# Will this change to a Trainium2 kernel pass its check?

The kernel runs 3 model parts in a row (tinyllama, hgrn, minicpm2) on the 8 cores of one Trainium2 chip. It is written with Tile and Bass and kept as a source tree under src/, which a build step joins into one file. The check builds it, runs it in the instruction-level simulator with the race detector on, and compares the outputs with a reference. The source before the change passes.

## The change

~~~diff
--- a/src/schedule.py
+++ b/src/schedule.py
@@ -17,13 +17,14 @@
             recurrence(cx, t, h)
             recurrence_feed_forward(cx, t, h)
         with cx.critical("decode_attention"):
-            decode_attention(cx, t, h, m)
-            arrived(cx, t.p.mixed, t.rows)
-        store(cx, outs[0], t.p.mixed)
+            decode_attention(cx, h, m)
+            arrived(cx, h.p.parts, h.rows)
+        store(cx, outs[1], h.p.parts)
         tc.no_sync_barrier()
         with cx.critical("decode_hidden"):
-            decode_hidden(cx, h, m)
-        store(cx, outs[1], h.p.parts)
+            decode_hidden(cx, t, m)
+            arrived(cx, t.p.mixed, [*t.rows, m.hall])
+        store(cx, outs[0], t.p.mixed)
         tc.no_sync_barrier()
         with cx.critical("decode_last"):
             m_ffn.ffn_out(cx, m)
@@ -92,10 +93,10 @@
     h_weights.bias(cx, h.p)
     m_weights.rotary(cx, m.p)
     run(ins[1])
+    run(ins[2])
     t.vectors.turn()
     h_weights.forget_bias(cx, h)
     m_weights.shape_rotary(cx, m.p)
-    run(ins[2])
     run(outs[0])
     h_gates.join_columns(cx, h)
     run(outs[1])
@@ -135,7 +136,7 @@
     run(ins[2])
     run(out(2, 0, "half0"))
     cx.stream.free("h_wd", cx.pe.now())
-def decode_attention(cx, t, h, m):
+def decode_attention(cx, h, m):
     keys = m_cache.turn_keys(cx, m)
     for _ in range(5):
         step(keys)
@@ -148,19 +149,18 @@
     run(keys)
     m_warm.warm_up(cx, m, 16)
     m_project.project(cx, m)
+    h_out.send_rows(cx, h, range(3), m.xall)
     m_warm.warm_up(cx, m, 4)
     m_scores.scores(cx, m)
     m_warm.warm_up(cx, m, 10)
     m_values.values(cx, m)
     m_warm.warm_up(cx, m, 16, "v3")
+def decode_hidden(cx, t, m):
     m_output.output(cx, m)
+    t_out.send_rows(cx, t, m.mixall)
     m_warm.warm_up(cx, m, 14, "v3")
-    t_out.send_rows(cx, t, m.mixall)
-    h_out.send_rows(cx, h, range(3))
-def decode_hidden(cx, h, m):
     m_ffn.ffn_in(cx, m)
     m_warm.warm_up(cx, m, 12, "wgu3")
-    arrived(cx, h.p.parts, [*h.rows, m.hall])
 def arrived(cx, tiles, marks):
     sp = cx.nc.sync
     cx.hold(sp, *marks)
--- a/src/states.py
+++ b/src/states.py
@@ -40,6 +40,6 @@
         *(gate(h.x1all, 0), h_wd),
         *(sent("x1_22"), k3, v3),
         *(sent("x3"), wo3, wgu3),
-        *(sent("mix3"), wd3),
+        *(sent("x13"), wd3),
     ]
 
~~~

## Review

The diff moves the stores, the row sends and the waits in src/schedule.py and renames one gate in src/states.py. This look opens src/schedule.py at the first hunk: which tiles, holds and critical sections surround the moved lines, and in which order do they stand?

~~~text
$ cat -n src/schedule.py | sed -n '1,80p'
1	from src.common.context import Context
2	from src.common.order import at_gap, pause, run, step, weave
3	from src.common.pipes import warm
4	from src.hgrn import ffn_in as h_in, ffn_out as h_out, gates as h_gates, output as h_output, weights as h_weights
5	from src.minicpm2 import cache as m_cache, entry as m_entry, ffn as m_ffn, output as m_output, project as m_project
6	from src.minicpm2 import scores as m_scores, values as m_values, warm as m_warm, weights as m_weights
7	from src.states import states
8	from src.tinyllama import attend as t_attend, entry as t_entry, ffn_in as t_in, ffn_out as t_out, output as t_output
9	from src.tinyllama import project as t_project, weights as t_weights
10	def build(tc, ins, outs):
11	    cx = Context(tc, ins, outs)
12	    with cx.stack:
13	        t, h, m = states(cx)
14	        with cx.critical("prompt"):
15	            prompt(cx, t, h, m)
16	        with cx.critical("recurrence"):
17	            recurrence(cx, t, h)
18	            recurrence_feed_forward(cx, t, h)
19	        with cx.critical("decode_attention"):
20	            decode_attention(cx, t, h, m)
21	            arrived(cx, t.p.mixed, t.rows)
22	        store(cx, outs[0], t.p.mixed)
23	        tc.no_sync_barrier()
24	        with cx.critical("decode_hidden"):
25	            decode_hidden(cx, h, m)
26	        store(cx, outs[1], h.p.parts)
27	        tc.no_sync_barrier()
28	        with cx.critical("decode_last"):
29	            m_ffn.ffn_out(cx, m)
30	            cx.exchange.finish()
31	            arrived(cx, [m.p.y2all], [m.y2all])
32	        cx.nc.sync.dma_start(out=outs[2][:, :], in_=flat(m.p.y2all))
33	def prompt(cx, t, h, m):
34	    three = range(3)
35	    projects, attends, outputs, x1s, ins, outs, t.ends = ([f(cx, t, i) for i in three] for f in (t_project.project, t_attend.attend, t_output.output, t_output.finish, t_in.ffn_in, t_out.ffn_out, t_out.finish))
36	    entries = [t_entry.entry(cx, t, i) for i in three]
37	    cx.stream.advance()
38	    t.vectors.clear()
39	    cx.consts.identity(t.gains.load, lambda: t_weights.rotary(cx, t.p, slice(0, 1)), cx.consts.load_mask)
40	    t.gains.turn()
41	    run(entries[0])
42	    t_weights.rotary(cx, t.p, slice(1, 3))
43	    cx.consts.load_own()
44	    cx.exchange.open()
45	    t.own.load()
46	    t_weights.own_columns(cx, t.p)
47	    x, here = cx.stream.get("x0")
48	    warm(cx, 8, x[:, 0:512], here)
49	    cx.stream.free("x0", *t.x_read[0], cx.pe.now())
50	    t_weights.shape_rotary(cx, t.p, slice(0, 1))
51	    step(projects[0], projects[0])
52	    cx.consts.shape_mask()
53	    keep_warm(cx, 9)
54	    run(projects[0])
55	    keep_warm(cx, 3)
56	    step(attends[0], entries[1], entries[1], attends[0])
57	    t_weights.shape_rotary(cx, t.p, slice(1, 3))
58	    keep_warm(cx, 2)
59	    step(projects[1], attends[0])
60	    run(entries[1])
61	    cx.stream.free("x1", *t.x_read[1])
62	    step(projects[1])
63	    run(attends[0])
64	    step(entries[2])
65	    keep_warm(cx, 3)
66	    run(outputs[0], projects[1])
67	    step(entries[2], projects[2], attends[1])
68	    run(entries[2])
69	    cx.stream.free("x2", *t.x_read[2])
70	    step(projects[2], attends[1])
71	    keep_warm(cx, 7, "wo")
72	    run(projects[2])
73	    keep_warm(cx, 2, "wo")
74	    step(attends[1])
75	    t.own.turn()
76	    keep_warm(cx, 4, "wo")
77	    step(attends[2])
78	    run(attends[1])
79	    keep_warm(cx, 3, "wo")
80	    run(outputs[1])
~~~

The lines showed the old order: hold on t.rows, store of mixed, barrier, hidden section, store of parts. This look reads on in src/schedule.py over the other hunks: what lies around run(ins[2]) and the sends?

~~~text
$ cat -n src/schedule.py | sed -n '81,160p'
81	    keep_warm(cx, 3, "wo")
82	    step(x1s[0], attends[2])
83	    keep_warm(cx, 3, "wo")
84	    run(x1s[0], attends[2], outputs[2])
85	    keep_warm(cx, 4, "w_gate")
86	    step(x1s[1])
87	    t_in.join_columns(cx, t)
88	    weave(ins[0], x1s[1], pause(5), x1s[2])
89	    step(ins[1])
90	    t_out.pad(cx, t)
91	    t.vectors.load(t.vectors.cleared)
92	    h_weights.bias(cx, h.p)
93	    m_weights.rotary(cx, m.p)
94	    run(ins[1])
95	    t.vectors.turn()
96	    h_weights.forget_bias(cx, h)
97	    m_weights.shape_rotary(cx, m.p)
98	    run(ins[2])
99	    run(outs[0])
100	    h_gates.join_columns(cx, h)
101	    run(outs[1])
102	    weave(outs[2], pause(1), t.ends[0])
103	    run(t.ends[1])
104	def keep_warm(cx, count, name="w_q"):
105	    w, here = cx.stream.get(name)
106	    warm(cx, count, w[:].rearrange("p k n -> p (k n)")[:, 0:512], here)
107	def recurrence(cx, t, h):
108	    three = range(3)
109	    h.glu_done, h.trail_free = t.glu_done, [t.down[2]]
110	    gates, h.x1s = ([f(cx, h, i) for i in three] for f in (h_gates.gates, h_output.finish))
111	    keep_warm(cx, 6, "yuf")
112	    step(gates[0])
113	    h_output.residual(cx, h, 0)
114	    h_output.residual(cx, h, 1)
115	    run(gates[0])
116	    h_output.send(cx, h, 0)
117	    step(t.ends[2])
118	    weave(gates[1], pause(5), t.ends[2])
119	    h.flow_free = t.y0[2]
120	    h_output.residual(cx, h, 2)
121	    h_output.send(cx, h, 1)
122	    keep_warm(cx, 6, "yuf")
123	    step(h.x1s[0])
124	    weave(gates[2], pause(1), h.x1s[0])
125	    h_output.send(cx, h, 2)
126	    keep_warm(cx, 6, "wo2")
127	def recurrence_feed_forward(cx, t, h):
128	    ins = [h_in.ffn_in(cx, h, i) for i in range(3)]
129	    out = lambda i, slot, *before: h_out.ffn_out(cx, h, i, slot, *cx.exchange.ends(*before))
130	    weave(ins[0], pause(1), h.x1s[1])
131	    step(h.x1s[2])
132	    weave(out(0, 0, "part"), h.x1s[2])
133	    run(ins[1])
134	    run(out(1, 1, "part"))
135	    run(ins[2])
136	    run(out(2, 0, "half0"))
137	    cx.stream.free("h_wd", cx.pe.now())
138	def decode_attention(cx, t, h, m):
139	    keys = m_cache.turn_keys(cx, m)
140	    for _ in range(5):
141	        step(keys)
142	    for i in (2, 0, 1):
143	        h_out.finish(cx, h, i)
144	    m.y1, m.early_free, m.hidden_free = h.y1[2], [h.x1[2]], cx.pe.now()
145	    m_entry.entry(cx, m)
146	    m_project.clear_queries(cx, m)
147	    m_ffn.shape_spread(cx, m)
148	    run(keys)
149	    m_warm.warm_up(cx, m, 16)
150	    m_project.project(cx, m)
151	    m_warm.warm_up(cx, m, 4)
152	    m_scores.scores(cx, m)
153	    m_warm.warm_up(cx, m, 10)
154	    m_values.values(cx, m)
155	    m_warm.warm_up(cx, m, 16, "v3")
156	    m_output.output(cx, m)
157	    m_warm.warm_up(cx, m, 14, "v3")
158	    t_out.send_rows(cx, t, m.mixall)
159	    h_out.send_rows(cx, h, range(3))
160	def decode_hidden(cx, h, m):
~~~

The lines before showed the sections but not the gates of the weight stream. This look opens src/states.py, where the diff renames the gate mix3 to x13: which names do the gates use, and what marks them?

~~~text
$ cat -n src/states.py | sed -n '1,60p'
1	from types import SimpleNamespace
2	from src.common.consts import Consts
3	from src.common.stream import Gate, Stream
4	from src.common.vectors import Vectors, own_rows
5	from src.hgrn import plan as h_plan, weights as h_weights
6	from src.minicpm2 import plan as m_plan, weights as m_weights
7	from src.tinyllama import output as t_output, plan as t_plan, weights as t_weights
8	def states(cx):
9	    t, h, m = SimpleNamespace(), SimpleNamespace(), SimpleNamespace()
10	    ti, hi, mi = cx.inputs("tinyllama"), cx.inputs("hgrn"), cx.inputs("minicpm2")
11	    cx.consts = Consts(cx)
12	    names, pieces = own_rows(h_weights.vectors(hi) + m_weights.vectors(mi))
13	    t.vectors = h.vectors = m.vectors = Vectors(cx, "late", names, pieces, cx.nc.gpsimd)
14	    t.own = Vectors(cx, "own_g", ["g", "g+"], t_weights.own_pieces(cx, ti), cx.nc.gpsimd, step=2, shuffle=t_output.own_order)
15	    t.gains = Vectors(cx, "gains", range(16), t_weights.gain_pieces(ti), cx.nc.scalar, step=16, area="parts", at=0)
16	    t.mixed, t.x1all, t.y0T, h.mixed, h.x1all, h.parts = {}, {}, {}, {}, {}, {}
17	    cx.stream = Stream(cx, order_of_loads(cx, t, h, ti, hi, mi))
18	    t.p = t_plan.plan(cx)
19	    h.p = h_plan.plan(cx, t.p)
20	    m.p = m_plan.plan(cx, h.p)
21	    for s, names in (
22	        (t, "x_read r hT projected turned v qkT p_read pT_read attended mixT x1 x1_turned hid parts down y0"),
23	        (h, "prepared s res clear x1 x1_turned hid y1"),
24	    ):
25	        for n in names.split():
26	            setattr(s, n, {})
27	    t.glu_done, t.next = None, h.p
28	    h.y0T, h.y0, h.trailed, h.done, h.gate_free = t.y0T, t.y0, [None, None], [None, None], [None, None]
29	    m.keys, h.rows, t.rows = {}, [], []
30	    return t, h, m
31	def order_of_loads(cx, t, h, ti, hi, mi):
32	    sent = lambda name: Gate(lambda: next(iter(cx.exchange.ends(name)), None))
33	    gate = lambda marks, i: Gate(lambda: marks.get(i))
34	    first, down = (lambda v: (v[:-3], v[-3:]))(t_weights.loads(cx, ti))
35	    yu_half, yuf, wo2, h_wgu, h_wd = h_weights.loads(hi)
36	    k3, wqkv3, v3, wo3, wgu3, wd3 = m_weights.loads(mi, lambda: t.x1.get(2))
37	    return [
38	        *first,
39	        *(gate(t.mixed, 2), yu_half, yuf, *down, wo2, h_wgu, wqkv3),
40	        *(gate(h.x1all, 0), h_wd),
41	        *(sent("x1_22"), k3, v3),
42	        *(sent("x3"), wo3, wgu3),
43	        *(sent("mix3"), wd3),
44	    ]
~~~

Two gates are built from marks (lines 39 and 40), three from exchange names: the lambda sent in src/states.py lines 32 and 43 asks cx.exchange.ends for mix3, which the diff turns into x13. This look asks of src: where are exchanges named, which functions send rows, and who reads mixall, xall, hall and rows?

~~~text
$ grep -rnE 'exchange\.|send_rows|mixall|\.xall|\.hall|\.rows|"(mix3|x13|x3)"|p\.parts|p\.mixed' src
src/states.py:29:    m.keys, h.rows, t.rows = {}, [], []
src/states.py:32:    sent = lambda name: Gate(lambda: next(iter(cx.exchange.ends(name)), None))
src/states.py:42:        *(sent("x3"), wo3, wgu3),
src/states.py:43:        *(sent("mix3"), wd3),
src/minicpm2/output.py:8:    x = p.mixall
src/minicpm2/output.py:10:    m = cx.pe.tick(chain(cx, bank.f[0:N, 0:OWN], [(x[:, k // GROUPS, N * (k % GROUPS) : N * (k % GROUPS) + N], w[:, k, :]) for k in range(8 * GROUPS)], {0: [*free, here, s.mixall]}))
src/minicpm2/output.py:18:    s.x1all = cx.exchange.gather("x13", p.xall[1][:], p.xm[1][:], end, stat)
src/minicpm2/values.py:34:    s.mixall = cx.exchange.gather("mix3", p.mixall[:], p.mix[:].rearrange("p g i c -> p (g i c)"), end)
src/minicpm2/project.py:4:from src.common.rows import join_halves
src/minicpm2/project.py:12:    x = p.xall[0]
src/minicpm2/project.py:13:    joined = join_halves(cx, x[:], N, N, s.xall)
src/minicpm2/project.py:14:    r = gathered_root(cx, p.cols[0:N, 0:3], x[:], 8, D, N, s.xall)
src/minicpm2/project.py:17:    m = cx.pe.tick(chain(cx, bank.f[0:N, 0:QKV], [(t, w[:, k, :]) for k, t in enumerate(operand(x))], {0: [*free, here, s.xall], 8: [joined]}))
src/minicpm2/plan.py:10:    p.xall = [tile("entry", f"xall3_{i}", [128, 8, 50], at=800 * i) for i in range(2)]
src/minicpm2/plan.py:11:    p.mixall = tile("entry", "mixall3", [64, 8, ROWS], at=1600)
src/minicpm2/plan.py:12:    p.hall = tile("entry", "hall3", [120, 8, 4 * N], at=2752)
src/minicpm2/plan.py:19:    p.mix = tile("early", "mix3", [64, GROUPS, PAIRS, 2])
src/minicpm2/weights.py:2:from src.common.rows import cut, paired, plain
src/minicpm2/ffn.py:4:from src.common.rows import join_halves
src/minicpm2/ffn.py:11:    x = p.xall[1]
src/minicpm2/ffn.py:34:    s.hall = cx.exchange.gather("hid3", p.hall[:], p.hT[:], end)
src/minicpm2/ffn.py:53:    m = cx.pe.tick(chain(cx, bank.f[0:N, 0:OWN], [(p.hall[:, k // FF_BLOCKS, N * (k % FF_BLOCKS) : N * (k % FF_BLOCKS) + N], w[:, k, :]) for k in range(8 * FF_BLOCKS)], {0: [*free, here, s.hall]}))
src/minicpm2/ffn.py:58:    s.y2all = cx.exchange.gather("y2", p.y2all[:], p.y2[:], end)
src/minicpm2/entry.py:24:    s.xall = cx.exchange.gather("x3", p.xall[0][:], p.xm[0][:], end, stat)
src/schedule.py:21:            arrived(cx, t.p.mixed, t.rows)
src/schedule.py:22:        store(cx, outs[0], t.p.mixed)
src/schedule.py:26:        store(cx, outs[1], h.p.parts)
src/schedule.py:30:            cx.exchange.finish()
src/schedule.py:44:    cx.exchange.open()
src/schedule.py:129:    out = lambda i, slot, *before: h_out.ffn_out(cx, h, i, slot, *cx.exchange.ends(*before))
src/schedule.py:158:    t_out.send_rows(cx, t, m.mixall)
src/schedule.py:159:    h_out.send_rows(cx, h, range(3))
src/schedule.py:163:    arrived(cx, h.p.parts, [*h.rows, m.hall])
src/common/reduce.py:38:    return cx.exchange.scatter(name, every[:], stage[:].rearrange("p c n -> p (c n)"), *ends)
src/common/vectors.py:6:        self.index, self.rows = {n: j for j, n in enumerate(names)}, len(names) // step
src/common/vectors.py:7:        self.stage = cx.arena.tile(area, name + "_rows", [self.rows, 128 * step], at=at)
src/common/vectors.py:8:        self.shuffle, self.loaded = shuffle, cx.arena.tile(area, name + "_loaded", [self.rows, 128 * step]) if shuffle else self.stage
src/common/vectors.py:21:        cx, nc, step, n = self.cx, self.cx.nc, self.step, self.rows
src/tinyllama/ffn_out.py:18:    s.parts[i] = yield from send_partial(cx, f"part{i}", p.stage[slot], p.parts[i], groups_of(NEXT, REST), hid, rows, *here, s.hid[i], s.attended[2], *cx.exchange.ends("mix"))
src/tinyllama/ffn_out.py:25:    bank, m = add_parts(cx, p.parts[i], slice(0, T), s.parts[i])
(63 lines in all)
~~~

The gate names need their makers, and the grep before covers the calls of x3, mix3 and x13. This look lists memory placement in src: at which areas and offsets do the plans put parts, mixed and the tiles near them?

~~~text
$ grep -rnE '(area|at)=|\.(place|sbuf|tile|alloc)\(' src
src/states.py:15:    t.gains = Vectors(cx, "gains", range(16), t_weights.gain_pieces(ti), cx.nc.scalar, step=16, area="parts", at=0)
src/minicpm2/plan.py:10:    p.xall = [tile("entry", f"xall3_{i}", [128, 8, 50], at=800 * i) for i in range(2)]
src/minicpm2/plan.py:11:    p.mixall = tile("entry", "mixall3", [64, 8, ROWS], at=1600)
src/minicpm2/plan.py:12:    p.hall = tile("entry", "hall3", [120, 8, 4 * N], at=2752)
src/minicpm2/plan.py:13:    p.y2all = tile("entry", "y2all", [N, 8, OWN], at=4288)
src/common/arena.py:40:    def tile(self, area, name, shape, dtype=BF16, at=None):
src/common/arena.py:47:    def reuse(self, area, at=0):
src/common/stream.py:33:                x.tile = cx.arena.tile(x.place[0], x.name, x.shape, at=x.place[1])
src/common/stream.py:41:            x.tile = cx.arena.tile("ring", x.name, x.shape, at=lo)
src/common/vectors.py:4:    def __init__(self, cx, name, names, pieces, engine, step=1, area="const", at=None, shuffle=None):
src/common/vectors.py:7:        self.stage = cx.arena.tile(area, name + "_rows", [self.rows, 128 * step], at=at)
src/common/vectors.py:8:        self.shuffle, self.loaded = shuffle, cx.arena.tile(area, name + "_loaded", [self.rows, 128 * step]) if shuffle else self.stage
src/common/vectors.py:9:        self.cols = cx.arena.tile("const", name + "_cols", [128, len(names)], F32)
src/common/exchange.py:8:        return self._send(name, every, mine, after, repeat="R p f -> S p R f")
src/common/exchange.py:21:        every = cx.arena.tile("const", "hello", [128, 8, 1], F32)
src/common/glu.py:2:def glu_columns(cx, work, out, gate, up, row, blocks, rows, *after, at=0):
src/tinyllama/plan.py:31:    p.wide_junk = tile("entry", "wide_junk", [128, 2048], at=2 * 4128)
src/tinyllama/plan.py:33:    p.stage.append(tile("work", "stage2", [128, 8, 256], at=8192))
src/hgrn/plan.py:8:    p.y0T = [tile("entry", f"y0T{i}", [128, 8, 258], at=4128 * i) for i in three]
src/hgrn/plan.py:9:    p.mixed = [tile("parts", f"mixed2_{i}", [128, 8, 192], at=4096 * i) for i in three]
src/hgrn/plan.py:10:    p.x1all = [tile("entry", f"x1all2_{i}", [128, 8, 258], at=4128 * i) for i in three]
src/hgrn/plan.py:11:    p.parts = [tile("parts", f"parts2_{i}", [128, 8, 192], at=4096 * i) for i in three]
src/hgrn/plan.py:12:    p.gate = tile("work", "gate_a", [128, 3, 128], F32, at=8192), tile("work", "gate_b", [64, 3, 128], F32, at=9728)
src/hgrn/plan.py:13:    p.soft = tile("work", "soft_a", [128, 3, 128], F32, at=11264), tile("work", "soft_b", [64, 3, 128], F32, at=12800)
src/hgrn/plan.py:14:    p.hid = [tile("work", f"hid2_{i}", [128, 512], at=at) for i, at in enumerate((6144, 7168, 14336))]
src/hgrn/plan.py:15:    p.stage = [tile("work", f"stage_h{i}", [128, 8, 192], at=3072 * i) for i in range(2)]
src/hgrn/plan.py:22:    p.x1 = tile("flow", "x1_2", [128, 3, 192], F32, at=0)
src/hgrn/plan.py:23:    p.res = tile("flow", "res2", [128, 3, 192], F32, at=7776)
src/hgrn/plan.py:24:    p.y1 = [tile("flow", f"y1_{i}", [128, 192], at=4608 + 384 * i) for i in three]
src/hgrn/ffn_in.py:28:            read, end = glu_columns(cx, p.glu, out, f[:, 0:2], f[:, 2:4], p.row[i][:], 2, 128, m, line, s.glu_done, at=at)
~~~

The listing tied x13 to src/minicpm2/output.py line 18 and mix3 to src/minicpm2/values.py line 34, both gathers. It held the send_rows calls but stopped before their definitions. The diff calls t_out.send_rows, imported from src/tinyllama/ffn_out.py: what does it read, write and mark?

~~~text
$ cat -n src/tinyllama/ffn_out.py | sed -n '1,60p'
1	from src.common.norm import squares
2	from src.common.pipes import turn_out
3	from src.common.reduce import add_parts, groups_of, send_partial
4	from src.common.types import ALU, F32
5	from src.tinyllama.config import HALF, NEXT, NEXT_D, OWN, REST, T, WHOLE
6	def pad(cx, s):
7	    pool, wd2 = cx.nc.gpsimd, cx.stream.loads["wd2"].tile
8	    cx.hold_pool(*cx.progress(), *cx.stream.room("wd2"))
9	    for x in [wd2[HALF:128, 1, :]] + [h[HALF:128, T * WHOLE :] for h in s.p.hid]:
10	        s.padded = cx.pool.tick(pool.memset(x, 0.0))
11	def ffn_out(cx, s, i):
12	    p = s.p
13	    w = [cx.stream.get(f"wd{j}") for j in range(3)]
14	    hid = [p.hid[i][:, T * k : T * k + T] for k in range(WHOLE + 1)]
15	    rows = [w[k // 2][0][:, k % 2, :] for k in range(WHOLE + 1)]
16	    here = [s.padded, *(mark for _, mark in w)]
17	    slot = (2, 0, 1)[i]
18	    s.parts[i] = yield from send_partial(cx, f"part{i}", p.stage[slot], p.parts[i], groups_of(NEXT, REST), hid, rows, *here, s.hid[i], s.attended[2], *cx.exchange.ends("mix"))
19	    s.down[i] = cx.pe.now()
20	    if i == 2:
21	        for j in range(3):
22	            cx.stream.free(f"wd{j}", s.down[i])
23	def finish(cx, s, i):
24	    nc, p = cx.nc, s.p
25	    bank, m = add_parts(cx, p.parts[i], slice(0, T), s.parts[i])
26	    y = p.y0[i]
27	    cx.hold(nc.vector, m, s.x1[i])
28	    s.y0[i] = end = cx.dve.tick(nc.vector.tensor_tensor(y[:], bank.f[:, 0:256], p.x1[:, i, :], ALU.add))
29	    cx.arena.wide.give(bank, end)
30	    yield
31	    out = turn_out(cx, y, 256, p.y0m[i], s.vectors.col("h_g_a", 2), end, s.vectors.ready)
32	    stat = squares(cx, p.junk[:, 0:NEXT], y[:, 0:NEXT], p.y0m[i][:].bitcast(F32)[:, 128:129], end)
33	    s.y0T[i] = cx.exchange.gather(f"y0t{i}", s.next.y0T[i][:], p.y0m[i][:], out, stat)
34	def send_rows(cx, s, *after):
35	    for i, (y, every) in enumerate(zip(s.p.y0, s.p.mixed)):
36	        rows = every[:].rearrange("p c n -> p (c n)")
37	        for name, cols, own in (("rows", slice(0, NEXT_D), slice(0, NEXT)), ("rest", slice(NEXT_D, 8 * OWN), slice(NEXT, OWN))):
38	            part = rows[:, cols].rearrange("p (c n) -> p c n", c=8)
39	            s.rows.append(cx.exchange.gather(f"{name}{i}", part, y[:, own], s.y0[i], *after))
~~~

Lines 34 to 39 of src/tinyllama/ffn_out.py gather the rows of y0 into t.p.mixed after s.y0 and the given marks. The diff sends into h.p.parts first. Where does src/tinyllama/plan.py put mixed and y0, given that src/hgrn/plan.py line 11 puts parts2 tiles in the area parts at 4096 * i?

~~~text
$ cat -n src/tinyllama/plan.py | sed -n '1,50p'
1	from types import SimpleNamespace
2	from src.common.types import F32
3	def plan(cx):
4	    tile, three = cx.arena.tile, range(3)
5	    p = SimpleNamespace()
6	    p.cs, p.cs_in, p.ready = tile("const", "cs", [128, 3, 2, 32]), {}, {}
7	    p.cos, p.sin = tile("const", "cosf", [128, 3, 64], F32), tile("const", "sinf", [128, 3, 64], F32)
8	    p.cols = tile("const", "cols", [128, 16], F32)
9	    p.soft_cols = tile("const", "soft_cols", [128, 36], F32)
10	    p.junk = tile("early", "junk", [128, 256], F32)
11	    p.hT = [tile("early", f"hT{i}", [128, 16, 128]) for i in three]
12	    p.qkT = tile("early", "qkT", [128, 3, 384])
13	    p.v = tile("early", "v", [128, 3, 64])
14	    p.first, p.second = (tile("early", n, [128, 5, 64], F32) for n in ("first", "second"))
15	    p.rot = [tile("early", f"rot{i}", [128, 6, 64]) for i in range(2)]
16	    cx.arena.reuse("early", 1024)
17	    p.glu = [tile("early", f"glu{i}", [128, 512], F32) for i in three]
18	    p.row = [tile("early", f"row{i}", [128, 128], F32) for i in three]
19	    cx.arena.reuse("early", 13312)
20	    p.hid = [tile("early", f"hid{i}", [128, 768]) for i in three]
21	    p.y0m = [tile("early", f"y0m{i}", [128, 258]) for i in three]
22	    p.mixT = [tile("flow", f"mixT{i}", [128, 256]) for i in three]
23	    p.x1 = tile("flow", "x1", [128, 3, 256], F32)
24	    p.x1m = [tile("flow", f"x1m{i}", [128, 258]) for i in three]
25	    p.y0 = [tile("flow", f"y0_{i}", [128, 256]) for i in three]
26	    p.xb = [tile("flow", f"xb{i}", [128, 256]) for i in range(2)]
27	    p.xown = tile("flow", "xown", [128, 3, 256])
28	    p.mixed = [tile("mix", f"mixed{i}", [128, 8, 256]) for i in three]
29	    p.x1all = [tile("entry", f"x1all{i}", [128, 8, 258]) for i in three]
30	    p.parts = [tile("parts", f"parts{i}", [128, 8, 256]) for i in three]
31	    p.wide_junk = tile("entry", "wide_junk", [128, 2048], at=2 * 4128)
32	    p.stage = [tile("work", f"stage{i}", [128, 8, 256]) for i in range(2)]
33	    p.stage.append(tile("work", "stage2", [128, 8, 256], at=8192))
34	    p.p = tile("work", "p", [128, 4, 384])
35	    p.pT = tile("work", "pT", [128, 4, 384])
36	    return p
~~~

Line 28 of src/tinyllama/plan.py puts mixed in the area mix; y0 lies in flow and the parts tiles in the area parts. The hazards are the shared area mix or parts, the entry tiles and the stream gate of wd3. Where do the loads named in src/states.py line 36 (k3, wqkv3, v3, wo3, wgu3, wd3) lie, per src/minicpm2/weights.py?

~~~text
$ cat -n src/minicpm2/weights.py | sed -n '1,40p'
1	from src.common.order import Mark
2	from src.common.rows import cut, paired, plain
3	from src.common.stream import Load
4	from src.common.types import ALU
5	from src.minicpm2.config import BLOCKS, E, FF, FF_ROWS, GROUPS, N, OWN, QKV
6	def loads(ins, until):
7	    cache = lambda n: [(lambda t: t[:], ins[n].rearrange("b o (p j) e -> p (b o) (j e)", j=BLOCKS))]
8	    qkv = []
9	    for n, lo, w in (("w_q", 0, OWN), ("w_k", OWN, E), ("w_v", OWN + E, E)):
10	        qkv += paired(ins[n], lo, w, OWN)
11	    small = lambda name, shape, pieces, step: Load(name, shape, cut(pieces, step))
12	    down = [(lambda t: t[:].rearrange("p (c j) n -> p c (j n)", j=2), ins["w_down"].rearrange("(c p j) n -> p c (j n)", p=FF_ROWS, j=2))]
13	    return [
14	        Load("k3", [128, N, BLOCKS * E], cache("k_past")),
15	        Load("wqkv3", [128, 12, QKV], qkv, place=("mix", 0), until=until),
16	        Load("v3", [128, N, BLOCKS * E], cache("v_past")),
17	        small("wo3", [64, 8 * GROUPS, OWN], plain(ins["w_o"], p=64), 12),
18	        small("wgu3", [128, 12, 2 * FF], paired(ins["w_gate"], 0, FF, OWN) + paired(ins["w_up"], FF, FF, OWN), 2),
19	        small("wd3", [FF_ROWS, 32, OWN], down, 4),
20	    ]
21	def vectors(ins):
22	    return [("m_" + n, ins[n]) for n in ("g_a", "g_m")]
23	def rotary(cx, p):
24	    nc, ins = cx.nc, cx.inputs("minicpm2")
25	    sem = cx.tc.alloc_semaphore("minicpm2_rotary")
26	    for j, n in enumerate(("cos", "sin")):
27	        nc.gpsimd.dma_start(out=p.cs[:, j, :], in_=ins[n].rearrange("o e -> (o e)").partition_broadcast(N)).then_inc(sem, 16)
28	    p.cs_in = Mark(sem, 32)
29	def shape_rotary(cx, p):
30	    dve = cx.nc.vector
31	    cx.hold(dve, p.cs_in)
32	    for h in range(2):
33	        cx.dve.tick(dve.tensor_copy(p.cos[:, 32 * h : 32 * h + 32], p.cs[:, 0, :]))
34	        p.ready = cx.dve.tick(dve.tensor_scalar(p.sin[:, 32 * h : 32 * h + 32], p.cs[:, 1, :], (-1.0, 1.0)[h], None, ALU.mult))
~~~

Line 15 of src/minicpm2/weights.py places wqkv3 at mix 0, where mixed also lies; the other loads, wd3 included, name no place. The gather calls now run in another order. How does src/common/exchange.py, named in the listing above, issue a gather, which semaphore and engine serve it, and what does ends return?

~~~text
$ cat -n src/common/exchange.py | sed -n '1,80p'
1	from src.common.order import Mark
2	from src.common.types import F32, I32
3	class Exchange:
4	    ARRIVALS = 16
5	    def __init__(self, cx):
6	        self.cx, self.sent = cx, []
7	    def gather(self, name, every, mine, *after):
8	        return self._send(name, every, mine, after, repeat="R p f -> S p R f")
9	    def scatter(self, name, every, mine, *after):
10	        return self._send(name, every, mine, after, rearrange="R p (S f) -> S p R f")
11	    def _send(self, name, every, mine, after, **pattern):
12	        cx, pool = self.cx, self.cx.nc.gpsimd
13	        arrived, done = (cx.tc.alloc_semaphore(f"{name}_{end}") for end in ("in", "out"))
14	        cx.hold(pool, *after)
15	        pool.remote_dma_broadcast_einops(every.bitcast(I32), mine.bitcast(I32), remote_sem=arrived, local_sem=done, **pattern)
16	        end = Mark(done, pool.remote_dma_broadcast_local_sem_inc)
17	        self.sent.append((name, end))
18	        return Mark(arrived, self.ARRIVALS)
19	    def open(self):
20	        cx, t = self.cx, self.cx.consts.minus_half
21	        every = cx.arena.tile("const", "hello", [128, 8, 1], F32)
22	        self.opened = self.gather("hello", every[:], t[:], cx.consts.half_ready)
23	    def ends(self, *kinds):
24	        return [end for name, end in self.sent if name.startswith(kinds)]
25	    def finish(self):
26	        self.cx.hold(self.cx.nc.gpsimd, self.opened, *self.ends(""))
~~~

Exchange lines 8 to 18 give each name its own semaphore pair and queue the send on gpsimd in program order; ends matches by prefix. The diff passes m.xall to the send of the rows into h.p.parts. What does src/hgrn/ffn_out.py, home of send_rows and finish, read from parts, and with which marks?

~~~text
$ cat -n src/hgrn/ffn_out.py | sed -n '1,60p'
1	from src.common.reduce import add_parts, groups_of, send_partial
2	from src.common.types import ALU
3	from src.hgrn.config import BLOCKS, OWN, T
4	def ffn_out(cx, s, i, slot, *free):
5	    p = s.p
6	    w, here = cx.stream.get("h_wd")
7	    hid = [p.hid[i][:, T * k : T * k + T] for k in range(BLOCKS)]
8	    early, late = s.hid[i]
9	    s.parts[i] = yield from send_partial(cx, f"half{i}", p.stage[slot], p.parts[i], groups_of(OWN), hid, [w[:, k, :] for k in range(BLOCKS)], here, early, *free, cut=2, then=[late])
10	def finish(cx, s, i):
11	    nc, p = cx.nc, s.p
12	    bank, m = add_parts(cx, p.parts[i], slice(0, T), s.parts[i])
13	    cx.hold(nc.vector, m, s.x1[i])
14	    s.y1[i] = cx.dve.tick(nc.vector.tensor_tensor(p.y1[i][:], bank.f[:, 0:OWN], p.x1[:, i, :], ALU.add))
15	    cx.arena.wide.give(bank, s.y1[i])
16	def send_rows(cx, s, tiles, *after):
17	    for i in tiles:
18	        s.rows.append(cx.exchange.gather(f"y1r{i}", s.p.parts[i][:], s.p.y1[i][:], s.y1[i], *after))
~~~

Lines 10 to 18 showed finish waiting on add_parts over parts before it writes y1, and send_rows targeting the same parts tiles. Schedule line 142 finishes 2, 0, 1, and line 144 hands on y1[2]. Does the x3 gather at src/minicpm2/entry.py line 24 wait, by a mark or an engine's order, on the finishes of 0 and 1?

~~~text
$ cat -n src/minicpm2/entry.py | sed -n '1,40p'
1	from src.common.norm import squares
2	from src.common.types import ACT, F32
3	from src.minicpm2.config import FIRST, HALF, N, OWN
4	def entry(cx, s):
5	    nc, p = cx.nc, s.p
6	    gains = s.vectors.col("m_g_a", 2)
7	    y, pick = p.y1[2], cx.consts.eye[:, FIRST : FIRST + N]
8	    (rows, free_rows), (cols, free_cols) = cx.arena.wide.take(), cx.arena.small.take()
9	    cx.hold(nc.tensor, s.y1, *free_rows, *free_cols)
10	    nc.tensor.matmul(cols.f[:, 0:N], y[:, 0:128], pick, start=True, stop=True)
11	    m = cx.pe.tick(nc.tensor.matmul(cols.f[0:HALF, N : 2 * N], y[:, 128:OWN], pick, start=True, stop=True))
12	    r = cx.pe.tick(nc.tensor.matmul(rows.f[0:N, 0:OWN], pick, y[:], start=True, stop=True))
13	    for x in p.xm:
14	        cx.hold_pool(*s.early_free)
15	        clear = cx.pool.tick(nc.gpsimd.memset(x[:], 0.0))
16	    cx.hold(nc.scalar, m, clear)
17	    cx.act.tick(nc.scalar.activation(p.xm[0][:, 0:N], cols.f[:, 0:N], ACT.Copy, scale=gains[:, 0:1]))
18	    end = cx.act.tick(nc.scalar.activation(p.xm[0][0:HALF, N : 2 * N], cols.f[0:HALF, N : 2 * N], ACT.Copy, scale=gains[0:HALF, 1:2]))
19	    cx.arena.small.give(cols, end)
20	    cx.hold(nc.vector, r, *s.early_free)
21	    s.res = cx.dve.tick(nc.vector.tensor_copy(p.res[:], rows.f[0:N, 0:OWN]))
22	    cx.arena.wide.give(rows, s.res)
23	    stat = squares(cx, p.junk[0:N, 0:OWN], p.res[:], p.xm[0][0:N].bitcast(F32)[:, N : N + 1], s.res)
24	    s.xall = cx.exchange.gather("x3", p.xall[0][:], p.xm[0][:], end, stat)
~~~

Lines 20 to 24 close it: the x3 send waits on stat, which follows s.res on the vector engine, in order behind the finishes of 0 and 1. Still open is the wd3 gate, renamed to x13. How does src/common/stream.py treat a gate, on which queue, and what guards ring room?

~~~text
$ cat -n src/common/stream.py | sed -n '1,80p'
1	from src.common.order import Mark
2	class Load:
3	    def __init__(self, name, shape, pieces, calm=False, place=None, until=None):
4	        self.name, self.shape, self.pieces, self.calm, self.place, self.until = name, shape, pieces, calm, place, until
5	        self.after, self.freed, self.mark, self.tile = [], None, None, None
6	    def bytes(self):
7	        n = 2
8	        for x in self.shape[1:]:
9	            n *= x
10	        return -(-n // 32) * 32
11	class Pad:
12	    def __init__(self, size):
13	        self.size = size
14	class Gate:
15	    def __init__(self, mark):
16	        self.mark = mark
17	class Stream:
18	    SEMS = 14
19	    def __init__(self, cx, loads):
20	        self.cx, self.queue = cx, [x for x in loads if not isinstance(x, Pad)]
21	        self.loads = {x.name: x for x in loads if isinstance(x, Load)}
22	        self.sems = [cx.tc.alloc_semaphore(f"stream{k}") for k in range(self.SEMS)]
23	        self.calm_sems = [cx.tc.alloc_semaphore(f"calm{k}") for k in range(2)]
24	        self.counts, self.sent = {}, 0
25	        size = cx.arena.end["ring"] - cx.arena.start["ring"]
26	        head, live = 0, []
27	        for x in loads:
28	            if isinstance(x, Pad):
29	                head += x.size
30	            if not isinstance(x, Load):
31	                continue
32	            if x.place:
33	                x.tile = cx.arena.tile(x.place[0], x.name, x.shape, at=x.place[1])
34	                continue
35	            if head + x.bytes() > size:
36	                head = 0
37	            lo, hi = head, head + x.bytes()
38	            x.after = [y for a, b, y in live if a < hi and lo < b]
39	            left = [(a, min(b, lo), y) for a, b, y in live if a < lo] + [(max(a, hi), b, y) for a, b, y in live if b > hi]
40	            live = left + [(lo, hi, x)]
41	            x.tile = cx.arena.tile("ring", x.name, x.shape, at=lo)
42	            head = hi
43	    def advance(self):
44	        cx, nc = self.cx, self.cx.nc
45	        while self.queue and self._may_go(self.queue[0]):
46	            x = self.queue.pop(0)
47	            if isinstance(x, Gate):
48	                cx.hold(nc.sync, x.mark())
49	                continue
50	            if callable(x):
51	                x()
52	                continue
53	            if not x.pieces:
54	                x.mark = [m for y in x.after for m in y.freed]
55	                continue
56	            for y in x.after:
57	                cx.hold(nc.sync, *y.freed)
58	            if x.until:
59	                cx.hold(nc.sync, x.until())
60	            if x.calm:
61	                for n, piece in enumerate(x.pieces):
62	                    x.mark = [x.mark[-1] if n else None, self._send(x, [piece], self.calm_sems[n % 2])]
63	            else:
64	                self.sent += 1
65	                x.mark = self._send(x, x.pieces, self.sems[self.sent % self.SEMS])
66	    def _send(self, x, pieces, sem):
67	        sp, count = self.cx.nc.sync, self.counts.get(sem.name, 0)
68	        if count:
69	            self.cx.hold(sp, Mark(sem, count))
70	        for part, source in pieces:
71	            source = source(sp) if callable(source) else source
72	            sp.dma_start(out=part(x.tile), in_=source).then_inc(sem, 16)
73	            count += 16
74	        self.counts[sem.name] = count
75	        return Mark(sem, count)
76	    def _may_go(self, x):
77	        if isinstance(x, Gate):
78	            return x.mark() is not None
79	        return callable(x) or (x.until is None or x.until() is not None) and all(y.freed is not None for y in x.after)
80	    def get(self, name):
~~~

Stream lines 43 to 79 answer the gate question: a gate is a wait on nc.sync, held back in program order until its mark exists, and ring loads wait on the freed marks of what lay there, where those marks are of the running section. The later turn of vectors and the tail of src/schedule.py were not opened. Does the changed kernel pass the check?

## Verdict

1. The change sends h rows after m.xall, before mix3, stores them first, sends t rows in decode_hidden, gates wd3 on x13 and runs ins[2] before the vector turn. 2. Weightiest risk: y1r rows land in h.p.parts while a peer still reduces them (src/hgrn/ffn_out.py 12 and 18). Before, mixall guarded this. Now x3 does: its send waits on stat, after s.res (entry.py 20-24), on the vector engine behind the y1 writes of 2, 0 and 1, which wait on add_parts (ffn_out.py 12-14). m.xall from 8 cores covers it. That risk is closed. 3. wqkv3 lies at mix 0 (weights.py 15), as does t.p.mixed (tinyllama/plan.py 28). The t rows still wait on mixall (tinyllama/ffn_out.py 39), which likely follows each core's projection; the projection itself reads wqkv3 before scores and values in schedule order. The guard is unchanged. 4. Counts: each gather name has its own semaphores (exchange.py 13), so no foreign increment. 5. Gate: x13 is sent in minicpm2/output.py 18, before ffn_in; wd3 goes out at a later advance, once the freed marks of its room exist (stream.py 79). The hold on nc.sync for h.rows needs gpsimd sends that are given m.xall and stand before mix3; no cycle was found. 6. Open, weighed small: the moved run(ins[2]), whose vector turn was not opened.

Forecast: passes.

## The check

~~~text
tile_stack_tinyllama_hgrn_minicpm2.py: 46 modules, 1692 lines
Relative error of output 0 in the simulator: 4.345e-03
Relative error of output 1 in the simulator: 6.004e-03
Relative error of output 2 in the simulator: 5.919e-03
1 passed
~~~

## What the pass rests on

The run passed with errors near 0.5 percent. The wait under suspicion is m.xall ahead of the h rows in decode_attention; src/minicpm2/output.py line 10 already holds mixall ahead of x13. Does src/minicpm2/project.py put any gpsimd wait on xall before the h rows are sent?

~~~text
$ cat -n src/minicpm2/project.py | sed -n '1,60p'
1	from src.common.norm import gathered_root
2	from src.common.pipes import chain, turn
3	from src.common.rope import rotate
4	from src.common.rows import join_halves
5	from src.common.types import ACT, ALU
6	from src.minicpm2.config import D, E, GROUPS, N, QKV, SCORE_SCALE
7	def operand(every):
8	    return [every[:, k, 0:N] for k in range(8)] + [every[:, 2 * k, N : 2 * N] for k in range(4)]
9	def project(cx, s):
10	    nc, p = cx.nc, s.p
11	    w, here = cx.stream.get("wqkv3")
12	    x = p.xall[0]
13	    joined = join_halves(cx, x[:], N, N, s.xall)
14	    r = gathered_root(cx, p.cols[0:N, 0:3], x[:], 8, D, N, s.xall)
15	    scale = p.cols[0:N, 2:3]
16	    bank, free = cx.arena.wide.take()
17	    m = cx.pe.tick(chain(cx, bank.f[0:N, 0:QKV], [(t, w[:, k, :]) for k, t in enumerate(operand(x))], {0: [*free, here, s.xall], 8: [joined]}))
18	    heads = bank.f[0:N, 0 : (GROUPS + 1) * E].rearrange("p (h e) -> p h e", e=E)
19	    read, end = rotate(cx, [p.rot[:, :, c, :] for c in range(2)], heads, p.cos[:], p.sin[:], scale, p.first[:], p.second[:], m, r, p.ready, s.hidden_free)
20	    cx.hold(nc.scalar, read)
21	    s.v = cx.act.tick(nc.scalar.activation(p.v[:], bank.f[0:N, (GROUPS + 1) * E : QKV], ACT.Copy, scale=scale))
22	    cx.arena.wide.give(bank, s.v)
23	    bank, m = turn(cx, [(lambda h, a=a: h[:, N * a : N * a + N], p.rot[:, a].rearrange("p c e -> p (c e)")) for a in range(GROUPS + 1)], end)
24	    cx.hold(nc.vector, m, s.q_clear)
25	    for c in range(2):
26	        half = slice(64 * c, 64 * c + 64)
27	        src = bank.h[half, 0 : (GROUPS + 1) * N].rearrange("p (a i c) -> p i a c", a=GROUPS + 1, c=2)[:, :, :, c]
28	        dst = p.q[half].rearrange("p (i s) -> p i s", s=78)[:, :, GROUPS * c : GROUPS * c + GROUPS]
29	        cx.dve.tick(nc.vector.tensor_scalar(dst, src[:, :, 0:GROUPS], SCORE_SCALE, None, ALU.mult))
30	        s.operands = cx.dve.tick(nc.vector.tensor_copy(p.k[half], src[:, :, GROUPS]))
31	    cx.arena.small.give(bank, s.operands)
32	def clear_queries(cx, s):
33	    cx.hold_pool(s.hidden_free)
34	    s.q_clear = cx.pool.tick(cx.nc.gpsimd.memset(s.p.q[:], 0.0))
~~~

This look turns to helpers called there by name: in src/common, which lines issue or hold the gpsimd engine, so that an indirect wait on xall would show?

~~~text
$ grep -rnE 'gpsimd|hold_pool|def (hold|hold_pool|progress|join_halves|gathered_root|squares|add_parts|turn_out)\b|cx\.pool' src/common
src/common/norm.py:2:def squares(cx, junk, x, out, *after):
src/common/norm.py:10:    cx.hold_pool(m, cx.consts.ready)
src/common/norm.py:11:    return cx.pool.tick(nc.gpsimd.tensor_tensor(out, mean, cx.consts.minus_half[0:n], ALU.pow))
src/common/norm.py:12:def gathered_root(cx, cols, every, slots, width, n, *after):
src/common/reduce.py:39:def add_parts(cx, every, rows, arrived):
src/common/rows.py:20:def join_halves(cx, every, col, n, *after):
src/common/vectors.py:11:        self.cleared = self.cx.pool.tick(self.cx.nc.gpsimd.memset(self.stage[:], 0.0))
src/common/pipes.py:33:def turn_out(cx, x, width, out, gains, *after):
src/common/exchange.py:12:        cx, pool = self.cx, self.cx.nc.gpsimd
src/common/exchange.py:26:        self.cx.hold(self.cx.nc.gpsimd, self.opened, *self.ends(""))
src/common/context.py:19:    def progress(self):
src/common/context.py:30:    def hold_pool(self, *marks):
src/common/context.py:31:        self.hold(self.nc.gpsimd, self.pool.now(), *marks)
~~~

Project passes xall to join_halves, gathered_root and the matmul chain, and src/common/norm.py puts a power step on gpsimd at lines 10 and 11. Does gathered_root, from line 12, also place on gpsimd an instruction that follows xall, which would order the h rows without their mark?

~~~text
$ cat -n src/common/norm.py | sed -n '1,40p'
1	from src.common.types import ACT, ALU, AX, EPS, F32
2	def squares(cx, junk, x, out, *after):
3	    cx.hold(cx.nc.scalar, cx.squared, *after)
4	    cx.squared = cx.act.tick(cx.nc.scalar.activation(junk, x, ACT.Square, accum_out=out))
5	    return cx.squared
6	def inverse_root(cx, out, mean, ss, width, *after):
7	    nc, n = cx.nc, out.shape[0]
8	    cx.hold(nc.vector, *after)
9	    m = cx.dve.tick(nc.vector.tensor_scalar(mean, ss, 1.0 / width, EPS, ALU.mult, ALU.add))
10	    cx.hold_pool(m, cx.consts.ready)
11	    return cx.pool.tick(nc.gpsimd.tensor_tensor(out, mean, cx.consts.minus_half[0:n], ALU.pow))
12	def gathered_root(cx, cols, every, slots, width, n, *after):
13	    nc = cx.nc
14	    pitch = every.shape[2] // 2
15	    parts = every[0:n].rearrange("p c f -> p (c f)").bitcast(F32).rearrange("p (c f) -> p f c", f=pitch)[:, pitch - 1, 0:slots]
16	    cx.hold(nc.vector, *after)
17	    m = cx.dve.tick(nc.vector.tensor_reduce(cols[:, 0:1], parts, AX.X, ALU.add))
18	    return inverse_root(cx, cols[:, 2:3], cols[:, 1:2], cols[:, 0:1], width, m)
19	def row(cx, out, scale, *after):
20	    nc = cx.nc
21	    bank, free = cx.arena.small.take()
22	    cx.hold(nc.tensor, *free, cx.consts.ready, *after)
23	    m = cx.pe.tick(nc.tensor.matmul(bank.f[:, 0:128], scale.to_broadcast([128, 128]), cx.consts.eye32[:], start=True, stop=True))
24	    cx.hold(nc.scalar, m)
25	    end = cx.act.tick(nc.scalar.activation(out, bank.f[:, 0:128], ACT.Copy))
26	    cx.arena.small.give(bank, end)
27	    return end
~~~

The listing gave join_halves at line 20 of src/common/rows.py: on which engine does it work, and does it wait on the given marks?

~~~text
$ cat -n src/common/rows.py | sed -n '15,40p'
15	    for part, src in pieces:
16	        for lo in range(0, src.shape[1], step):
17	            mid = slice(lo, min(lo + step, src.shape[1]))
18	            out.append((lambda t, part=part, mid=mid: part(t)[:, mid], src[:, mid]))
19	    return out
20	def join_halves(cx, every, col, n, *after):
21	    v = every.rearrange("p (c h) f -> p c h f", h=2)
22	    cx.hold(cx.nc.scalar, *after)
23	    return cx.act.tick(cx.nc.scalar.activation(v[64:128, :, 0, col : col + n], v[0:64, :, 1, col : col + n], ACT.Copy))
~~~

Norm lines 16 to 18 and 10 to 11 show that gathered_root reduces after xall on vector and its power step on gpsimd waits for that, so the h rows queued behind project are ordered after xall even without the mark; join_halves waits on scalar. The order after xall has two carriers, mark and place. Does the kernel race when both are taken away?

The order of the h rows after the arrival of x3 from every core guards h.p.parts. It rests on the mark m.xall and on the place behind project, whose power step on gpsimd follows xall. The patch sends the rows before project and drops the mark, so the rows sends are given no mark but the core's own y1, and stand behind its own x3 send. A peer may still be reading parts2 tiles in add_parts when the rows land there. Nothing orders that read with the remote write, so the race detector should report a data race.

~~~diff
--- a/src/schedule.py
+++ b/src/schedule.py
@@ -148,8 +148,8 @@
     m_ffn.shape_spread(cx, m)
     run(keys)
     m_warm.warm_up(cx, m, 16)
+    h_out.send_rows(cx, h, range(3))
     m_project.project(cx, m)
-    h_out.send_rows(cx, h, range(3), m.xall)
     m_warm.warm_up(cx, m, 4)
     m_scores.scores(cx, m)
     m_warm.warm_up(cx, m, 10)
~~~

The race detector should stop the run with RaceCondition on a parts2 tile, between a y1r row broadcast from one core and the add_parts read on another core.

~~~text
tile_stack_tinyllama_hgrn_minicpm2.py: 46 modules, 1692 lines
E   concourse.bass_interp.WorkerRaceCondition: Worker process crashed during simulation: 1 (exit code 1), 2 (exit code 1), 3 (exit code 1), 4 (exit code 1), 5 (exit code 1), 6 (exit code 1), 7 (exit code 1), 8 (exit code 1)
E   Worker 1 raised bass_rust.RaceCondition: Multi-core race on timed_kernel/parts2_0_200: prior op issued by core 0, current op issued by core 5 (detected on core 0)
E   WRITE(timed_kernel/parts2_0_200) without proper synchronization with prior op READ(timed_kernel/parts2_0_200) which is core 0 PE instruction #1732, but this WRITE is only synchronized with core 0 PE instructions through #1668.
E   Prior Instruction I-3157 :  PE Matmult out=[dt.float32@bank2_set:[[512, 128], [1, 192]]] in=[dt.bfloat16@timed_kernel/parts2_0_200_set+960:[[1536, 128], [1, 192]], dt.bfloat16@timed_kernel/eye_95_set:[[128, 128], [1, 128]]] start_tensor_calc=False stop_tensor_calc=False tile_size=(128, 128) tile_position=(0, 0)  layer=timed_kernel
E   Current Instruction I-3325 :  PL RemoteDMABroadcastHostgenTriggerAnt wait:S[dve]>=214 out=[dt.int32@timed_kernel/parts2_0_200_set:[[768, 128], [1, 768]]] in=[dt.int32@timed_kernel/y1_0_224_set:[[96, 128], [1, 96]]] contiguous_bytes=384 remote_sem=178 remote_sem_name=y1r0_in local_sem_update=SyncUpdate(sync_type='semaphore', id=179, ant_name='y1r0_out', update_mode='sem-add-imm', update_value=16, update_reg=None) src_stride_d=0 src_stride_i=262144 src_stride_j=0 dst_stride_s=384 dst_stride_i=262144 dst_stride_j=0 dim_i=128 dim_j=1 dst_shared=False cce=0 cce_dtype=0 replica_group_size=8 port_peer_only=False  layer=timed_kernel
E   Prior READ AP: PhysicalAccessPattern(ap=[[1536, 128], [1, 192]], offset=960, dtype=dt.bfloat16, dynamic_ap_info=None, memref='timed_kernel/parts2_0_200', memsetref='timed_kernel/parts2_0_200_set', shape_register=None, bass_ap=None)
E   Current WRITE AP: PhysicalAccessPattern(ap=[[768, 128], [1, 96]], offset=480, dtype=dt.int32, dynamic_ap_info=None, memref='timed_kernel/parts2_0_200', memsetref='timed_kernel/parts2_0_200_set', shape_register=None, bass_ap=None)
E   Shadow view of prior READ:1674
E   Shadow view of current WRITE:1227
E   Prior Instruction Traceback:
E     File "test_sim_stack_tinyllama_hgrn_minicpm2.py", line 1161, in test_tile_stack_tinyllama_hgrn_minicpm2
E       _rtest()
E     File "test_sim_stack_tinyllama_hgrn_minicpm2.py", line 867, in test_tile_stack_tinyllama_hgrn_minicpm2
E       _ret = tile_stack_tinyllama_hgrn_minicpm2_kernel(tc, ins, outs)
E     File "src/main.py:6, in tile_stack_tinyllama_hgrn_minicpm2_kernel
E       schedule__build(tc, ins, outs)
E     File "src/schedule.py:20, in schedule__build
E       schedule__decode_attention(cx, h, m)
E     File "src/schedule.py:144, in schedule__decode_attention
E       hgrn_ffn_out__finish(cx, h, i)
E     File "src/hgrn/ffn_out.py:12, in hgrn_ffn_out__finish
E       bank, m = common_reduce__add_parts(cx, p.parts[i], slice(0, hgrn_config__T), s.parts[i])
E     File "src/common/reduce.py:44, in common_reduce__add_parts
E       inst = pe.matmul(bank.f[0 : rows.stop - rows.start, 0:n], cx.consts.eye[:, rows], every[:, c, :], start=c == 0, stop=c == 7)
E   Current Instruction Traceback:
E     File "test_sim_stack_tinyllama_hgrn_minicpm2.py", line 1161, in test_tile_stack_tinyllama_hgrn_minicpm2
E       _rtest()
E     File "test_sim_stack_tinyllama_hgrn_minicpm2.py", line 867, in test_tile_stack_tinyllama_hgrn_minicpm2
E       _ret = tile_stack_tinyllama_hgrn_minicpm2_kernel(tc, ins, outs)
E     File "src/main.py:6, in tile_stack_tinyllama_hgrn_minicpm2_kernel
E       schedule__build(tc, ins, outs)
E     File "src/schedule.py:20, in schedule__build
E       schedule__decode_attention(cx, h, m)
E     File "src/schedule.py:151, in schedule__decode_attention
E       hgrn_ffn_out__send_rows(cx, h, range(3))
E     File "src/hgrn/ffn_out.py:18, in hgrn_ffn_out__send_rows
E       s.rows.append(cx.exchange.gather(f"y1r{i}", s.p.parts[i][:], s.p.y1[i][:], s.y1[i], *after))
E     File "src/common/exchange.py:8, in gather
E       return self._send(name, every, mine, after, repeat="R p f -> S p R f")
E     File "src/common/exchange.py:15, in _send
E       pool.remote_dma_broadcast_einops(every.bitcast(common_types__I32), mine.bitcast(common_types__I32), remote_sem=arrived, local_sem=done, **pattern)
E     File "concourse/bass.py", line 830, in remote_dma_broadcast_einops
E   (The other workers' errors are in this exception's `raised`, and on stderr.)
1 failed
~~~

## Why

In src/schedule.py the changed kernel sends the y1r rows into the parts2 tiles after m_project.project and with the mark m.xall. Each core's x3 send waits on stat, which waits on s.res (src/minicpm2/entry.py lines 20 to 24); s.res stands on the vector engine behind the y1 writes, which wait on add_parts. With the rows sent before project and the mark dropped, the run failed with RaceCondition on parts2_0, core 5's broadcast against core 0's matmul read. Mark and place went together, so the runs isolate neither. The mixed tiles, the x13 gate and the moved run(ins[2]) were not isolated. What held was rows overwriting parts2 after the arrival of a gather that every core sends behind its own reads of them; sent behind the sender's own reads alone, they raced.

Read before the verdict: src/schedule.py:1-80, src/schedule.py:81-160, src/states.py:1-60, src/tinyllama/ffn_out.py:1-60, src/tinyllama/plan.py:1-50, src/minicpm2/weights.py:1-40, src/common/exchange.py:1-80, src/hgrn/ffn_out.py:1-60, src/minicpm2/entry.py:1-40, src/common/stream.py:1-80.
